# Will this change to a Trainium2 kernel pass its check?

The kernel runs 3 model parts in a row (loftr, citri, dsdec) on the 8 cores of one Trainium2 chip. It is written with Tile and Bass and kept as a source tree under src/, which a build step joins into one file. The check builds it, runs it in the instruction-level simulator with the race detector on, and compares the outputs with a reference. The source before the change passes.

## The change

~~~diff
--- a/src/citri/pool.py
+++ b/src/citri/pool.py
@@ -4,7 +4,7 @@
 from src.common.sync import wait
 from src.common.vectors import add_bias, of
 MEAN, SQUEEZE, EXCITE, ROWS = 0, 1, 3, (0, 3)
-def run(k, s):
+def run(k, s, piece):
     nc, v = k.nc, k.nc.vector
     ps = k.bank16(SQUEEZE)[:, 0:128]
     wait(v, s.pe(nc.tensor.transpose(ps, k["land_hsum"][:, :], k["ident"][:, :])))
@@ -20,10 +20,12 @@
     m = s.dve(v.scalar_tensor_tensor(k["mean16"][:, :], k["mean"][:, :], 1.0 / 1024, of(k, "citri_b_down0", 0, CHUNKS),
                                      ALU.mult, ALU.add))
     sq, ex = k.bank(SQUEEZE)[:, 0:1], k.bank(EXCITE)[:, 0:CHUNKS]
+    piece()
     wait(nc.tensor, m)
     m = chain(k, sq, [(k["w_sq"][:, c, :], k["mean16"][:, c:c + 1]) for c in range(CHUNKS)])
     wait(nc.scalar, s.pe(m))
     m = s.act(nc.scalar.activation(k["squeezed"][:, :], sq.to_broadcast([128, 128]), ACT.Relu, bias=of(k, "citri_b_sq0")))
+    piece()
     wait(nc.tensor, m)
     for c in range(CHUNKS):
         m = nc.tensor.matmul(ex[:, c:c + 1], k["w_ex"][:, 128 * c:128 * c + 128], k["squeezed"][:, 0:1], start=True, stop=True)
@@ -31,6 +33,7 @@
     m = s.dve(v.tensor_tensor(k["gate"][:, :], ex, of(k, "citri_b_ex0", 0, CHUNKS), ALU.add))
     wait(nc.scalar, m)
     m = s.act(nc.scalar.activation(k["gate"][:, :], k["gate"][:, :], ACT.Sigmoid))
+    piece()
     wait(v, m)
     return last, s.dve(v.tensor_tensor(k["gls"][:, :], k["gate"][:, :], of(k, "citri_ls0", 0, CHUNKS), ALU.mult))
 def rows(k, s):
--- a/src/dsdec/run.py
+++ b/src/dsdec/run.py
@@ -10,16 +10,14 @@
         cache.pieces(k, s, numbers, engines)
         warm.spin(k, spins, bank=cache.SPIN)
 def beside_states(k):
-    lists = cache.touched(range(4))
-    with Section(k, "cache_a", pe=lists["pe"] + " vec_rows2 b5", act=lists["act"], dve=lists["dve"] + " vecs2 b5") as s:
-        cache.pieces(k, s, range(4))
-        s.early(vectors.turn(k, s, vectors.SECOND, "vec_rows2", "vecs2", 5), "vecs2")
-        warm.spin(k, 9, bank=cache.SPIN)
+    with Section(k, "beside_states", pe="vec_rows2 ident ones b4 b5", dve="vecs2 b5") as s:
+        vectors.turn(k, s, vectors.SECOND, "vec_rows2", "vecs2", 5)
+        warm.spin(k, 8, bank=cache.SPIN)
 def turn_behind_norm(k):
-    with Section(k, "cache_b", pe="lat3 lat4 ident ones b3 b5 b6 b7", act="latT b7", dve="latT b5 b6") as s:
-        for i, engine, bank in ((7, "dve", 6), (8, "act", 7), (9, "dve", 5)):
+    with Section(k, "cache_b", pe="lat1 lat2 lat3 ident ones b3 b4 b5 b6 b7", act="latT b4 b7", dve="latT b5 b6") as s:
+        for i, engine, bank in ((3, "dve", 6), (4, "act", 7), (5, "dve", 5), (6, "act", 4)):
             cache.piece(k, s, i, engine, (), bank)
-        warm.spin(k, 3, bank=3)
+        warm.spin(k, 1, bank=3)
 def turn_uk(k):
     with Section(k, "dsdec_uk", pe="w_uk ident b6 b7", act="ukT b7", dve="ukT b6") as s:
         cache.keys_up(k, s)
@@ -29,13 +27,17 @@
 def query(k):
     with Section(k, "dsdec_query",
                  pe="ones land_hsum parts w_sq mean16 squeezed w_ex sqT ident hT1 w_qd0 w_qd1 w_kv qn ukT qnT qr "
-                    "b0 b1 b3 b4 b5 b6 b7",
-                 act="vecs2 squeezed gate xdT sqT qnT msg_q b1 b5 b6",
-                 dve="parts mean vecs2 mean16 gate gls y48 x48 xdT hT1 small qn kvs turns qc qs qr msg_q b0 b1 b3 b4 b7",
+                    "lat3 lat4 b0 b1 b2 b3 b4 b5 b6 b7",
+                 act="vecs2 squeezed gate xdT sqT qnT msg_q latT b1 b5 b6",
+                 dve="parts mean vecs2 mean16 gate gls y48 x48 xdT hT1 small qn kvs turns qc qs qr msg_q latT b0 b1 b3 b4 b5 b7",
                  pool="small half") as s:
-        last, gate = pool.run(k, s)
+        spare = iter(((7, "dve", 4), (8, "dve", 5), (9, "act", 6)))
+        def piece():
+            i, engine, bank = next(spare)
+            cache.piece(k, s, i, engine, (), bank)
+        last, gate = pool.run(k, s, piece)
         s.early(last, "w_down0 w_down1 w_down2 w_down3")
-        warm.spin(k, 6, bank=5)
+        warm.spin(k, 3, bank=2)
         absorb.run(k, s, *project.run(k, s, finish.kept(k, s, gate)))
 def wait_for_queries(k):
     lists = cache.touched(BESIDE_QUERIES)
--- a/src/loftr/keys.py
+++ b/src/loftr/keys.py
@@ -3,52 +3,61 @@
 from src.common.sync import wait
 from src.common.vectors import add_bias
 from src.loftr.config import CHUNKS, HEAD, ROWS, TAIL
-TILES = {"a": (0, ROWS), "b": (ROWS, TAIL)}
 BANKS = {"ka": 2, "kb": 3, "va": 4, "vb": 5}
+STATE = (0, 1, 6, 7)
+def groups(k, what):
+    return [(k.bank(BANKS[what])[TAIL * c:TAIL * c + TAIL, 0:128], slice(128 * c, 128 * c + 128)) for c in range(CHUNKS)]
 def project(k, s, what, ready):
-    first, rows = TILES[what[1]]
-    out, weight = k.bank(BANKS[what])[0:rows, :], k["w_" + what[0]]
+    weight = k["w_" + what[0]]
     wait(k.nc.tensor, *ready)
-    return s.pe(chain(k, out, [(k["hT"][:, c, first:first + rows], weight[:, c, :]) for c in range(CHUNKS)], start=False))
+    if what[1] == "a":
+        return s.pe(chain(k, k.bank(BANKS[what]), [(k["hT"][:, c, 0:ROWS], weight[:, c, :]) for c in range(CHUNKS)], start=False))
+    for c in range(CHUNKS):
+        for out, cols in groups(k, what):
+            m = k.nc.tensor.matmul(out, k["hT"][:, c, ROWS:ROWS + TAIL], weight[:, c, cols], start=False, stop=c == CHUNKS - 1)
+    return s.pe(m)
 def biases(k):
     for what, bank in BANKS.items():
-        rows = TILES[what[1]][1]
-        add_bias(k, k.bank(bank)[0:rows, :], "loftr_b_" + what[0], rows=rows)
+        if what[1] == "a":
+            add_bias(k, k.bank(bank), "loftr_b_" + what[0])
+        else:
+            for out, cols in groups(k, what):
+                add_bias(k, out, "loftr_b_" + what[0], rows=TAIL, cols=cols)
 def run(k, s, ready):
-    nc = k.nc
+    nc, v = k.nc, k.nc.vector
     done = {what: project(k, s, what, ready if what == "ka" else ()) for what in BANKS}
+    z = {"a": k.bank(BANKS["ka"]), "b": k.bank(BANKS["kb"])[:, 0:128]}
     low, expd, key = {}, {}, {}
-    for t, (_, rows) in TILES.items():
-        wait(nc.vector, done["k" + t])
-        low[t] = s.dve(nc.vector.tensor_scalar(k["km" + t][0:rows, :], k.bank(BANKS["k" + t])[0:rows, :], 0.0, None, ALU.min))
+    for t in "ab":
+        wait(v, done["k" + t])
+        low[t] = s.dve(v.tensor_scalar(k["km" + t][:, :], z[t], 0.0, None, ALU.min))
         wait(nc.scalar, low[t])
-        expd[t] = s.act(nc.scalar.activation(k["ke" + t][0:rows, :], k["km" + t][0:rows, :], ACT.Exp))
-    for t, (_, rows) in TILES.items():
-        wait(nc.vector, expd[t])
-        key[t] = s.dve(nc.vector.scalar_tensor_tensor(k["k" + t][0:rows, :], k.bank(BANKS["k" + t])[0:rows, :], 1.0,
-                                                      k["ke" + t][0:rows, :], ALU.add, ALU.max))
+        expd[t] = s.act(nc.scalar.activation(k["ke" + t][:, :], k["km" + t][:, :], ACT.Exp))
+    for t in "ab":
+        wait(v, expd[t])
+        key[t] = s.dve(v.scalar_tensor_tensor(k["k" + t][:, :], z[t], 1.0, k["ke" + t][:, :], ALU.add, ALU.max))
     wait(nc.scalar, done["va"])
     va = s.act(nc.scalar.copy(k["vxa"][:, :, 0:HEAD], k.bank(BANKS["va"]).rearrange("p (h e) -> p h e", e=HEAD)))
-    wait(nc.vector, done["vb"])
-    vb = s.dve(nc.vector.tensor_copy(k["vxb"][0:TAIL, :, 0:HEAD], k.bank(BANKS["vb"])[0:TAIL, :].rearrange("p (h e) -> p h e", e=HEAD)))
+    wait(v, done["vb"])
+    vb = s.dve(v.tensor_copy(k["vxb"][:, :, 0:HEAD], k.bank(BANKS["vb"])[:, 0:128].rearrange("p (h e) -> p h e", e=HEAD)))
     state(k, s, (key["a"], va), (key["b"], vb))
 def state(k, s, ready_a, ready_b):
-    nc = k.nc
-    out = [k.bank(b)[:, 0:260].rearrange("p (c n) -> p c n", c=2) for b in (0, 1)]
-    for t, ready in (("a", ready_a), ("b", ready_b)):
-        rows = TILES[t][1]
-        wait(nc.tensor, *ready)
-        for i in range(CHUNKS):
-            m = nc.tensor.matmul(out[i // 2][:, i % 2, :], k["k" + t][0:rows, 128 * i:128 * i + 128],
-                                 k["vx" + t][0:rows, 2 * i:2 * i + 2, :], start=t == "a" and i % 2 == 0,
-                                 stop=t == "b", skip_group_check=True)
-            if t == "b" and i % 2:
-                wait(nc.scalar if i == 3 else nc.vector, s.pe(m))
+    nc, out = k.nc, [k.bank(b)[:, 0:2 * (HEAD + 1)] for b in STATE]
+    wait(nc.tensor, *ready_a)
+    for i in range(CHUNKS):
+        nc.tensor.matmul(out[i], k["ka"][:, 128 * i:128 * i + 128], k["vxa"][:, 2 * i:2 * i + 2, :], start=True, stop=False)
+    wait(nc.tensor, *ready_b)
+    for i in range(CHUNKS):
+        rows = slice(TAIL * i, TAIL * i + TAIL)
+        m = nc.tensor.matmul(out[i], k["kb"][rows, :], k["vxb"][rows, :, :], start=False, stop=True)
+    m = s.pe(m)
     part = k["part"][:, :].rearrange("p (c n) -> p c n", c=CHUNKS)
-    for half in range(2):
+    wait(nc.vector, m)
+    wait(nc.scalar, m)
+    for i in (0, 2, 1, 3):
         for lo, cols in ((0, slice(0, 65)), (64, slice(65, 130))):
-            to, source = part[lo:lo + 64, 2 * half:2 * half + 2, :], out[half][lo:lo + 64, :, cols]
-            if half:
+            to, source = part[lo:lo + 64, i, :], out[i][lo:lo + 64, cols]
+            if i > 1:
                 s.act(nc.scalar.copy(to, source))
             else:
                 s.dve(nc.vector.tensor_copy(to, source))
--- a/src/loftr/norm_in.py
+++ b/src/loftr/norm_in.py
@@ -8,11 +8,12 @@
     a = norms.centre(k, s, outa, xa, k["stat_a"], root_a)
     b = norms.centre(k, s, outb, xb, k["stat_b"][0:SIDE], root_b)
     return a, b
-def turned(k, s, a, b, out, gain, bias, banks, ready_a, ready_b):
+def turned(k, s, a, b, out, gain, bias, banks, ready_a, ready_b, between=lambda: None):
     nc, marks = k.nc, []
     views = [k.bank16(bank)[:, 0:2 * TOKENS].rearrange("p (c t) -> p c t", c=2) for bank in banks]
     wait(nc.tensor, ready_a)
     turn.blocks(k, lambda c: views[c // 2][:, c % 2, 0:ROWS], a, range(4))
+    between()
     wait(nc.tensor, ready_b)
     for half, engine in enumerate((nc.vector, nc.scalar)):
         wait(engine, s.pe(turn.blocks(k, lambda c: views[half][:, c % 2, ROWS:TOKENS], b, (2 * half, 2 * half + 1), slice(0, SIDE))))
@@ -20,8 +21,8 @@
         affine = turn.affine_act if c > 1 else turn.affine_dve
         marks.append(affine(k, s, out[:, c, :], views[c // 2][:, c % 2, :], of(k, gain, c), of(k, bias, c)))
     return marks[1], marks[3]
-def first(k, s, a, b, *vectors):
+def first(k, s, a, b, vectors, between):
     for engine in (k.nc.scalar, k.nc.vector):
-        wait(engine, *vectors)
-    return turned(k, s, k["xna"], k["xnb"], k["hT"], "loftr_g_a", "loftr_b_a", (0, 1), a, b)
+        wait(engine, vectors)
+    return turned(k, s, k["xna"], k["xnb"], k["hT"], "loftr_g_a", "loftr_b_a", (0, 1), a, b, between)
 
--- a/src/loftr/plan.py
+++ b/src/loftr/plan.py
@@ -14,16 +14,16 @@
         Slot("land_state", (128, 8, LAND), BF16, w, 7392, "load", "state"),
         Slot("sx", (128, CHUNKS, 130), BF16, w, 11552, "load", "mix"),
         Slot("vxa", (128, HEADS, 65), BF16, w, 13600, "load", "keys"),
-        Slot("vxb", (128, HEADS, 65), BF16, w, 14656, "load", "keys"),
+        Slot("vxb", (128, 2, 65), BF16, w, 14656, "load", "keys"),
         Slot("ka", (128, 512), BF16, w, 15712, "keys", "keys"),
-        Slot("kb", (128, 512), BF16, w, 16736, "keys", "keys"),
+        Slot("kb", (128, 128), BF16, w, 16736, "keys", "keys"),
         Slot("mixT", (128, CHUNKS, TOKENS), BF16, w, 17760, "mix", "attn_out"),
         Slot("x2a", (128, 512), F32, w, 19136, "attn_out", "mlp"),
         Slot("x2b", (128, 512), F32, w, 21184, "attn_out", "mlp"),
         Slot("kma", (128, 512), F32, w, 23232, "keys", "keys"),
         Slot("kea", (128, 512), BF16, w, 25280, "keys", "keys"),
-        Slot("kmb", (128, 512), F32, w, 26304, "keys", "keys"),
-        Slot("keb", (128, 512), BF16, w, 28352, "keys", "keys"),
+        Slot("kmb", (128, 128), F32, w, 26304, "keys", "keys"),
+        Slot("keb", (128, 128), BF16, w, 28352, "keys", "keys"),
         Slot("qm", (128, CHUNKS, TOKENS), F32, w, 23232, "query", "query"),
         Slot("qe", (128, CHUNKS, TOKENS), BF16, w, 25984, "query", "query"),
         Slot("mixa", (128, 512), BF16, w, 23232, "mix", "mix"),
--- a/src/loftr/run.py
+++ b/src/loftr/run.py
@@ -8,26 +8,27 @@
 def front(k):
     with Section(k, "loftr_front",
                  pe="ones vec_rows tap_rows xna xnb hT ident pick bias w_k w_v ka kb vxa vxb b0 b1 b2 b3 b4 b5 b6 b7",
-                 act="primed half hT vecs kma kea kmb keb vxa part b1 b4",
-                 dve="xa xb stats statsb stat_a stat_b xna xnb vecs hT kma kmb kea keb ka kb vxb part b0 b2 b3 b5 b7",
+                 act="primed half hT vecs kma kea kmb keb vxa b1 b4 b6 b7",
+                 dve="xa xb stats statsb stat_a stat_b xna xnb vecs hT kma kmb kea keb ka kb vxb b0 b1 b2 b3 b5 b7",
                  pool="stat_a stat_b half") as s:
         warm.prime(k, s, ACT.Exp)
         warm.spin(k, 13, bank=6)
         normed = norm_in.normed(k, s, k["xa"][:, :], k["xb"][0:SIDE, :], k["xna"][:, :], k["xnb"][0:SIDE, :])
         early = vectors.turn(k, s, vectors.FIRST, "vec_rows", "vecs", 7)
+        warm.spin(k, 3, bank=6)
+        ready = norm_in.first(k, s, *normed, early, lambda: warm.spin(k, 2, bank=6))
         keys.biases(k)
         warm.spin(k, 3, bank=6)
-        ready = norm_in.first(k, s, *normed, early)
-        warm.spin(k, 2, bank=6)
-        s.early(vectors.turn(k, s, vectors.TAPS, "tap_rows", "taps", 7, early), "taps")
-        warm.spin(k, 2, bank=6)
         keys.run(k, s, ready)
+        s.early(("act", s.count["act"]), "part")
+        s.early(("dve", s.count["dve"]), "part")
+        s.early(vectors.turn(k, s, vectors.TAPS, "tap_rows", "taps", 5), "taps")
 def queries(k):
     with Section(k, "loftr_query", pe="hT w_q b2 b3", act="qm qe", dve="vecs b_q1 qm qe qT b2 b3") as s:
         query.run(k, s)
 def middle(k):
     with Section(k, "loftr_middle",
-                 pe="land_state ident sx qT mixa mixb mixT xa xb pick bias1 x2na x2nb h2T hidT xT_lo xT_hi un lat2 lat3 ones "
+                 pe="land_state ident sx qT mixa mixb mixT xa xb pick bias1 x2na x2nb h2T hidT xT_lo xT_hi un lat0 lat1 ones "
                     "b0 b1 b2 b3 b4 b5 b6 b7",
                  act="primed half sx mixT x2a x2b h2T hidT xT_hi edges cstat un hTc vecs2 latT b0 b1 b2 b3 b4 b5",
                  dve="sx inv mixa mixb mixT stats statsb stat_a stat_b x2na x2nb h2T x2a x2b ident taps diag_a xT_lo edges "
@@ -39,8 +40,10 @@
         def piece(*numbers, bank=None):
             for i in numbers:
                 pieces.append(cache.piece(k, s, i, "act", pieces[-1] if pieces else (), bank))
-        mixed = mix.run(k, s, state_in, lambda *read: (attn_out.start(k, *state_in, *read), piece(4), warm.spin(k, 2, bank=6)))
-        h2, x2 = attn_out.run(k, s, mixed, lambda: (warm.spin(k, 3, bank=6), piece(5), warm.spin(k, 3, bank=6)))
+        warm.spin(k, 4, bank=6)
+        mixed = mix.run(k, s, state_in, lambda *read: (attn_out.start(k, *state_in, *read), piece(0), warm.spin(k, 2, bank=6)))
+        h2, x2 = attn_out.run(k, s, mixed, lambda: (warm.spin(k, 3, bank=6), piece(1), warm.spin(k, 3, bank=6)))
+        warm.spin(k, 4, bank=4)
         hidden = mlp.up(k, s, h2)
         diag = taps.by_dve(k, s, 0)
         mlp.biases(k, x2)
@@ -58,7 +61,7 @@
         last = conv.convolve(k, s, 3)
         s.early(last, "diag_b")
         warm.spin(k, 3, bank=4)
-        piece(6, bank=2)
+        piece(2, bank=2)
         warm.spin(k, 3, bank=4)
         normed = conv.normed(k, s, first, last)
         s.early(normed[0], "b6 b7")
--- a/src/schedule.py
+++ b/src/schedule.py
@@ -47,15 +47,14 @@
 def first_layers(k):
     loads(k)
     loftr.front(k)
-    taps.by_pool(k, 2)
     gather(k, 0, k["land_state"][:, :, :], k["part"][:, :])
-    taps.by_pool(k, 3)
+    for c in (2, 3, 1):
+        taps.by_pool(k, c)
     k.stream.pause("land_state")
     lat = dsdec_load.cache(k)
-    k.stream.run("stream_loftr2", [lat[2], *loftr_load.weights(k, "w_mup", "w_mdown"), lat[3], lat[4]])
-    k.stream.run("stream_citri", citri_load.weights(k))
+    k.stream.run("stream_loftr2", loftr_load.weights(k, "w_mup", "w_mdown") + lat[2:4])
+    k.stream.run("stream_citri", citri_load.weights(k) + lat[4:5])
     loftr.queries(k)
-    taps.by_pool(k, 1)
     dsdec.beside_states(k)
     loftr.middle(k)
     dsdec.turn_behind_norm(k)
~~~

## Review

The diff moves cache pieces among cache_a, loftr_middle, cache_b and dsdec_query, adds spins on banks 4 and 6, and spreads the loftr state over banks 0, 1, 6 and 7. From src/loftr/run.py around its hunks: in what order does the code of loftr_middle run, and what do the Section lists declare?

~~~text
$ cat -n src/loftr/run.py | sed -n '1,80p'
1	from src.citri import conv, taps
2	from src.common import vectors, warm
3	from src.common.names import ACT
4	from src.common.sync import Section
5	from src.dsdec import cache
6	from src.loftr import attn_out, handover, keys, mix, mlp, norm_in, query, state
7	from src.loftr.config import SIDE
8	def front(k):
9	    with Section(k, "loftr_front",
10	                 pe="ones vec_rows tap_rows xna xnb hT ident pick bias w_k w_v ka kb vxa vxb b0 b1 b2 b3 b4 b5 b6 b7",
11	                 act="primed half hT vecs kma kea kmb keb vxa part b1 b4",
12	                 dve="xa xb stats statsb stat_a stat_b xna xnb vecs hT kma kmb kea keb ka kb vxb part b0 b2 b3 b5 b7",
13	                 pool="stat_a stat_b half") as s:
14	        warm.prime(k, s, ACT.Exp)
15	        warm.spin(k, 13, bank=6)
16	        normed = norm_in.normed(k, s, k["xa"][:, :], k["xb"][0:SIDE, :], k["xna"][:, :], k["xnb"][0:SIDE, :])
17	        early = vectors.turn(k, s, vectors.FIRST, "vec_rows", "vecs", 7)
18	        keys.biases(k)
19	        warm.spin(k, 3, bank=6)
20	        ready = norm_in.first(k, s, *normed, early)
21	        warm.spin(k, 2, bank=6)
22	        s.early(vectors.turn(k, s, vectors.TAPS, "tap_rows", "taps", 7, early), "taps")
23	        warm.spin(k, 2, bank=6)
24	        keys.run(k, s, ready)
25	def queries(k):
26	    with Section(k, "loftr_query", pe="hT w_q b2 b3", act="qm qe", dve="vecs b_q1 qm qe qT b2 b3") as s:
27	        query.run(k, s)
28	def middle(k):
29	    with Section(k, "loftr_middle",
30	                 pe="land_state ident sx qT mixa mixb mixT xa xb pick bias1 x2na x2nb h2T hidT xT_lo xT_hi un lat2 lat3 ones "
31	                    "b0 b1 b2 b3 b4 b5 b6 b7",
32	                 act="primed half sx mixT x2a x2b h2T hidT xT_hi edges cstat un hTc vecs2 latT b0 b1 b2 b3 b4 b5",
33	                 dve="sx inv mixa mixb mixT stats statsb stat_a stat_b x2na x2nb h2T x2a x2b ident taps diag_a xT_lo edges "
34	                     "cstats cstat un hTc vecs2 b0 b1 b2 b3 b4 b5",
35	                 pool="stat_a stat_b cstat half xT_lo xT_hi x48s") as s:
36	        state_in = state.run(k, s)
37	        warm.prime(k, s, ACT.Gelu_apprx_tanh)
38	        pieces = []
39	        def piece(*numbers, bank=None):
40	            for i in numbers:
41	                pieces.append(cache.piece(k, s, i, "act", pieces[-1] if pieces else (), bank))
42	        mixed = mix.run(k, s, state_in, lambda *read: (attn_out.start(k, *state_in, *read), piece(4), warm.spin(k, 2, bank=6)))
43	        h2, x2 = attn_out.run(k, s, mixed, lambda: (warm.spin(k, 3, bank=6), piece(5), warm.spin(k, 3, bank=6)))
44	        hidden = mlp.up(k, s, h2)
45	        diag = taps.by_dve(k, s, 0)
46	        mlp.biases(k, x2)
47	        y = {("a", 0): mlp.down(k, s, "a", 0, hidden), ("b", 0): mlp.down(k, s, "b", 0), ("a", 1): mlp.down(k, s, "a", 1)}
48	        _, low = handover.run(k, s, 0, y["a", 0], y["b", 0])
49	        y["b", 1] = mlp.down(k, s, "b", 1)
50	        s.early(("pe", s.count["pe"]), "w_o w_mup w_mdown")
51	        conv.convolve(k, s, 0, low, diag)
52	        turned, high = handover.run(k, s, 1, y["a", 1], y["b", 1])
53	        for half, ready in enumerate((low, high)):
54	            handover.kept(k, s, half, ready)
55	        first = conv.convolve(k, s, 1)
56	        s.early(first, "diag_a")
57	        conv.convolve(k, s, 2, high)
58	        last = conv.convolve(k, s, 3)
59	        s.early(last, "diag_b")
60	        warm.spin(k, 3, bank=4)
61	        piece(6, bank=2)
62	        warm.spin(k, 3, bank=4)
63	        normed = conv.normed(k, s, first, last)
64	        s.early(normed[0], "b6 b7")
65	        s.early(normed[1], "b6 b7")
66	        conv.turned(k, s, *normed)
67	        for mark in (turned, y["b", 1]):
68	            s.early(mark, "y0a y0b")
~~~

src/loftr/run.py shows the insertion point after attn_out.run on line 43, while act and dve both declare b4 on lines 32 to 34; banks 4 and 6 are not resolved there. Hazards named: a spin on bank 4 over unread data, front banks 6 and 7, partition-packed key groups, late part writes, lat slots, banks of the pieces in dsdec_query. What does src/loftr/attn_out.py hold in bank 4, and who reads it after the last wait?

~~~text
$ cat -n src/loftr/attn_out.py | sed -n '1,60p'
1	from src.common.matmul import chain
2	from src.common.sync import wait
3	from src.common.vectors import add_bias
4	from src.loftr import norm_in
5	from src.loftr.config import CHUNKS, ROWS, SIDE
6	TILES = {"a": (0, ROWS), "b": (ROWS, SIDE)}
7	BANKS = {"a": 4, "b": 5}
8	def start(k, *ready):
9	    nc = k.nc
10	    wait(nc.tensor, *ready)
11	    for t, (_, rows) in TILES.items():
12	        out = k.bank(BANKS[t])[0:rows, :]
13	        add_bias(k, out, "loftr_b_o", rows=rows)
14	        nc.tensor.matmul(out, k["ident"][0:rows, 0:rows], k["x" + t][0:rows, :], start=False, stop=False)
15	def run(k, s, mixed, meanwhile):
16	    nc, done = k.nc, {}
17	    for t, (first, rows) in TILES.items():
18	        out = k.bank(BANKS[t])[0:rows, :]
19	        for half in range(2):
20	            wait(nc.tensor, *([mixed[half]] if t == "a" else ()))
21	            terms = [(k["mixT"][:, c, first:first + rows], k["w_o"][:, c, :]) for c in range(CHUNKS)][2 * half:2 * half + 2]
22	            m = chain(k, out, terms, start=False, stop=half == 1)
23	        done[t] = s.pe(m)
24	    a, b = norm_in.normed(k, s, k.bank(BANKS["a"]), k.bank(BANKS["b"])[0:SIDE, :], k["x2na"][:, :], k["x2nb"][0:SIDE, :],
25	                          (done["a"],), (done["b"],))
26	    meanwhile()
27	    h2 = norm_in.turned(k, s, k["x2na"], k["x2nb"], k["h2T"], "loftr_g_m", "loftr_b_m", (0, 1), a, b)
28	    for t, ready in (("a", a), ("b", b)):
29	        rows = TILES[t][1]
30	        wait(nc.scalar, ready)
31	        m = s.act(nc.scalar.copy(k["x2" + t][0:rows, :], k.bank(BANKS[t])[0:rows, :]))
32	    return h2, m
~~~

src/loftr/attn_out.py puts the attention output of tile a in bank 4 (line 7); line 31 has the scalar engine copy bank 4 to x2a after turned has been issued, and run has no tensor wait on that copy. Following warm.spin of the added line in src/loftr/run.py: what does src/common/warm.py write into the named bank, and does it wait first?

~~~text
$ cat -n src/common/warm.py | sed -n '1,40p'
1	def spin(k, count, bank=7):
2	    one = k["ones"][:, 0:1]
3	    for _ in range(count):
4	        k.nc.tensor.matmul(k.bank(bank), one.to_broadcast([128, 128]), one.to_broadcast([128, 512]), start=True, stop=True)
5	def prime(k, s, func):
6	    return s.act(k.nc.scalar.activation(k["primed"][:, :], k["half"][:, :], func))
~~~

src/common/warm.py lines 1 to 4 hold no wait, and each pass overwrites all 128 rows and 512 columns of the bank. The spin on bank 4 can therefore meet the copy on line 31 of src/loftr/attn_out.py. From the diff's groups in src/loftr/keys.py: what are TAIL, the vxb fill, add_bias and the lat slots, which could make the build refuse first or a read come out unwritten?

~~~text
$ grep -rnE '\bTAIL\b|vxb|def add_bias|def bank|"lat|\blat\b|def early|def touched|PIECES|def chain' src
src/schedule.py:54:    lat = dsdec_load.cache(k)
src/schedule.py:55:    k.stream.run("stream_loftr2", [lat[2], *loftr_load.weights(k, "w_mup", "w_mdown"), lat[3], lat[4]])
src/common/sync.py:19:    def early(self, mark, names):
src/common/arena.py:8:    "latn": 27 * KB,
src/common/arena.py:9:    "latt": 30 * KB,
src/common/vectors.py:23:        Slot("bias1", (2, 512), BF16, "latt", 27648, "load", "mlp"),
src/common/vectors.py:34:def add_bias(k, out, name, i=0, rows=128, cols=slice(0, 512)):
src/common/matmul.py:1:def chain(k, out, terms, start=True, stop=True, shared=False):
src/common/kernel.py:14:    def bank(self, i):
src/common/kernel.py:17:    def bank16(self, i):
src/loftr/handover.py:3:from src.loftr.config import HALO, ROWS, SIDE, TAIL
src/loftr/handover.py:7:    left, right = ROWS + TAIL, ROWS + TAIL + HALO
src/loftr/config.py:1:ROWS, TAIL, HALO = 128, 32, 5
src/loftr/config.py:2:SIDE = TAIL + 2 * HALO
src/loftr/plan.py:17:        Slot("vxb", (128, HEADS, 65), BF16, w, 14656, "load", "keys"),
src/loftr/run.py:10:                 pe="ones vec_rows tap_rows xna xnb hT ident pick bias w_k w_v ka kb vxa vxb b0 b1 b2 b3 b4 b5 b6 b7",
src/loftr/run.py:12:                 dve="xa xb stats statsb stat_a stat_b xna xnb vecs hT kma kmb kea keb ka kb vxb part b0 b2 b3 b5 b7",
src/loftr/load.py:3:from src.loftr.config import HALO, ROWS, TAIL
src/loftr/load.py:6:    side = [(0, TAIL, rank * TAIL + 1024), (TAIL, HALO, (rank * ROWS + 1024 - HALO) % 1024),
src/loftr/load.py:7:            (TAIL + HALO, HALO, rank * ROWS + ROWS)]
src/loftr/load.py:16:    nc.gpsimd.memset(k["vxb"][:, :, 64:65], 1.0)
src/loftr/keys.py:5:from src.loftr.config import CHUNKS, HEAD, ROWS, TAIL
src/loftr/keys.py:6:TILES = {"a": (0, ROWS), "b": (ROWS, TAIL)}
src/loftr/keys.py:33:    vb = s.dve(nc.vector.tensor_copy(k["vxb"][0:TAIL, :, 0:HEAD], k.bank(BANKS["vb"])[0:TAIL, :].rearrange("p (h e) -> p h e", e=HEAD)))
src/dsdec/config.py:13:PIECES = (128, 128, 96)
src/dsdec/plan.py:6:    lat = [Slot(f"lat{b}", (128, PASTC, 512), BF16, "latn", 4096 * b, "load", "context") for b in range(SEQS)]
src/dsdec/plan.py:11:    return lat + pairs + [
src/dsdec/plan.py:12:        Slot("rot", (128, SEQS // 2, PASTC, 128), BF16, "latn", 24576, "load", "cache"),
src/dsdec/plan.py:13:        Slot("latT", (128, SEQS, LATC, 512), BF16, "latt", 0, "cache", "scores"),
src/dsdec/plan.py:14:        Slot("rotT", (128, SEQS // 2, 512), BF16, "latt", 24576, "cache", "scores"),
src/dsdec/run.py:7:LATS = " ".join(f"lat{b}" for b in range(6))
src/dsdec/run.py:19:    with Section(k, "cache_b", pe="lat3 lat4 ident ones b3 b5 b6 b7", act="latT b7", dve="latT b5 b6") as s:
src/dsdec/ffn.py:5:from src.dsdec.config import CHUNKS, EPS, HID, PAD, PART, PIECES, WIDTH
src/dsdec/ffn.py:49:    for n, size in enumerate(PIECES):
src/dsdec/ffn.py:54:    s.dve(v.tensor_copy(k["hidTd"][0:PIECES[2], 2, :], ps[0:PIECES[2], 2, :]))
src/dsdec/ffn.py:59:        for n, size in enumerate(PIECES):
src/dsdec/cache.py:5:PIECES = [(b, c) for b in range(SEQS) for c in range(0, LATC, 2)] + [(0, LATC), (2, LATC)]
src/dsdec/cache.py:7:    nc, (b, c) = k.nc, PIECES[i]
src/dsdec/cache.py:13:            source = k["rot"][:, b + x, n, :] if c == LATC else k[f"lat{b}"][:, n, 128 * (c + x):128 * (c + x) + 128]
src/dsdec/cache.py:16:    out = k["rotT"][:, b:b + count, :] if c == LATC else k["latT"][:, b, c:c + 2, :]
(51 lines in all)
~~~

The grep shows TAIL 32, a memset of the ones over all 128 partitions of vxb (src/loftr/load.py line 16), add_bias with rows and cols, and piece numbers that follow PIECES in src/dsdec/cache.py. From cache.piece in the diff: does src/dsdec/cache.py wait before the write into a bank, what does it mark, and what does touched list?

~~~text
$ cat -n src/dsdec/cache.py | sed -n '1,60p'
1	from src.common import warm
2	from src.common.sync import wait
3	from src.dsdec.config import LATC, OWN_HEADS, PASTC, SEQS
4	BANK, SPIN = {"dve": 6, "act": 7}, 4
5	PIECES = [(b, c) for b in range(SEQS) for c in range(0, LATC, 2)] + [(0, LATC), (2, LATC)]
6	def piece(k, s, i, engine, last=(), bank=None):
7	    nc, (b, c) = k.nc, PIECES[i]
8	    count = min(2, SEQS // 2 - b) if c == LATC else 2
9	    ps = k.bank16(bank or BANK[engine]).rearrange("p (x s e) -> p x s e", x=2, s=PASTC)[:, 0:count]
10	    wait(nc.tensor, *last)
11	    for x in range(count):
12	        for n in range(PASTC):
13	            source = k["rot"][:, b + x, n, :] if c == LATC else k[f"lat{b}"][:, n, 128 * (c + x):128 * (c + x) + 128]
14	            m = nc.tensor.transpose(ps[:, x, n, :], source, k["ident"][:, :])
15	    m = s.pe(m)
16	    out = k["rotT"][:, b:b + count, :] if c == LATC else k["latT"][:, b, c:c + 2, :]
17	    ps = ps.rearrange("p x s e -> p x (s e)")
18	    if engine == "act":
19	        wait(nc.scalar, m)
20	        return (s.act(nc.scalar.copy(out, ps)),)
21	    wait(nc.vector, m)
22	    return (s.dve(nc.vector.tensor_copy(out, ps)),)
23	def pieces(k, s, numbers, engines=("act", "dve"), spins=2):
24	    last = dict.fromkeys(engines, ())
25	    for n, i in enumerate(numbers):
26	        engine = engines[n % len(engines)]
27	        last[engine] = piece(k, s, i, engine, last[engine])
28	        warm.spin(k, spins, bank=SPIN)
29	    return last
30	def touched(numbers, engines=("act", "dve")):
31	    out = {"pe": {"ident", "ones", f"b{SPIN}"}}
32	    for n, i in enumerate(numbers):
33	        (b, c), engine = PIECES[i], engines[n % len(engines)]
34	        out["pe"] |= {"rot" if c == LATC else f"lat{b}", f"b{BANK[engine]}"}
35	        out.setdefault(engine, set()).update({"rotT" if c == LATC else "latT", f"b{BANK[engine]}"})
36	    return {engine: " ".join(sorted(names)) for engine, names in out.items()}
37	def keys_up(k, s, *ready):
38	    nc, marks = k.nc, []
39	    wait(nc.tensor, *ready)
40	    for h in range(OWN_HEADS):
41	        ps = k.bank16(BANK["act"] - h)[:, 0:512]
42	        for c in range(LATC):
43	            m = nc.tensor.transpose(ps[:, 128 * c:128 * c + 128], k["w_uk"][:, c, h, :], k["ident"][:, :])
44	        marks.append(s.pe(m))
45	    wait(nc.scalar, marks[1])
46	    s.act(nc.scalar.copy(k["ukT"][:, 0, :], k.bank16(BANK["act"])[:, 0:512]))
47	    wait(nc.vector, marks[1])
48	    s.dve(nc.vector.tensor_copy(k["ukT"][:, 1, :], k.bank16(BANK["act"] - 1)[:, 0:512]))
~~~

The same grep pointed to early in src/common/sync.py. From s.early and wait in the diff: does a Section order two engines inside itself, so that the spin on bank 4 would wait for the copy to x2a, or does an explicit wait alone do so?

~~~text
$ cat -n src/common/sync.py | sed -n '1,60p'
1	ENGINES = ("pe", "act", "dve", "pool")
2	def lines(tc):
3	    return {e: tc.alloc_semaphore(f"line_{e}") for e in ENGINES}
4	class Section:
5	    def __init__(self, k, name, **uses):
6	        self.k, self.uses, self.done = k, uses, {}
7	        self.count = dict.fromkeys(ENGINES, 0)
8	        self.guard = k.tc.tile_critical(name=name, done=self.done)
9	    def __enter__(self):
10	        self.guard.__enter__()
11	        return self
12	    def __exit__(self, *error):
13	        if error[0] is None:
14	            for e, names in self.uses.items():
15	                assert self.count[e], f"{e} has no mark"
16	                self.early((self.k.lines[e], self.count[e]), names)
17	            assert all(e in self.uses for e in ENGINES if self.count[e]), "an engine's tensors are not listed"
18	        return self.guard.__exit__(*error)
19	    def early(self, mark, names):
20	        mark = (self.k.lines.get(mark[0], mark[0]), mark[1]) if isinstance(mark[0], str) else mark
21	        self.done.setdefault(mark, []).extend(self.k[n][:] for n in names.split())
22	    def _mark(self, engine, inst):
23	        self.count[engine] += 1
24	        inst.then_inc(self.k.lines[engine], 1)
25	        return self.k.lines[engine], self.count[engine]
26	    def pe(self, inst):
27	        return self._mark("pe", inst)
28	    def act(self, inst):
29	        return self._mark("act", inst)
30	    def dve(self, inst):
31	        return self._mark("dve", inst)
32	    def pool(self, inst):
33	        return self._mark("pool", inst)
34	def wait(engine, *marks):
35	    for sem, count in marks:
36	        engine.wait_ge(sem, count)
~~~

src/dsdec/cache.py lines 9 to 22 show the tensor engine in a piece waiting on the marks in last alone, not on a bank, and the scalar or vector engine waiting for the piece's transposes; cache.touched gives the lists, and src/common/sync.py shows Section adding no wait between engines inside itself. From norm_in.turned in attn_out.run: do src/loftr/norm_in.py lines give the tensor engine any wait that follows the copy of bank 4, and what runs on the scalar engine ahead of it?

~~~text
$ cat -n src/loftr/norm_in.py | sed -n '1,30p'
1	from src.common import norms, turn
2	from src.common.sync import wait
3	from src.common.vectors import of
4	from src.loftr.config import EPS, ROWS, SIDE, TOKENS
5	def normed(k, s, xa, xb, outa, outb, ready_a=(), ready_b=()):
6	    root_a = norms.statistics(k, s, [xa], k["stats"], k["stat_a"][:, :], EPS, [ready_a])
7	    root_b = norms.statistics(k, s, [xb], k["statsb"][0:SIDE], k["stat_b"][0:SIDE, :], EPS, [ready_b])
8	    a = norms.centre(k, s, outa, xa, k["stat_a"], root_a)
9	    b = norms.centre(k, s, outb, xb, k["stat_b"][0:SIDE], root_b)
10	    return a, b
11	def turned(k, s, a, b, out, gain, bias, banks, ready_a, ready_b):
12	    nc, marks = k.nc, []
13	    views = [k.bank16(bank)[:, 0:2 * TOKENS].rearrange("p (c t) -> p c t", c=2) for bank in banks]
14	    wait(nc.tensor, ready_a)
15	    turn.blocks(k, lambda c: views[c // 2][:, c % 2, 0:ROWS], a, range(4))
16	    wait(nc.tensor, ready_b)
17	    for half, engine in enumerate((nc.vector, nc.scalar)):
18	        wait(engine, s.pe(turn.blocks(k, lambda c: views[half][:, c % 2, ROWS:TOKENS], b, (2 * half, 2 * half + 1), slice(0, SIDE))))
19	    for c in range(4):
20	        affine = turn.affine_act if c > 1 else turn.affine_dve
21	        marks.append(affine(k, s, out[:, c, :], views[c // 2][:, c % 2, :], of(k, gain, c), of(k, bias, c)))
22	    return marks[1], marks[3]
23	def first(k, s, a, b, *vectors):
24	    for engine in (k.nc.scalar, k.nc.vector):
25	        wait(engine, *vectors)
26	    return turned(k, s, k["xna"], k["xnb"], k["hT"], "loftr_g_a", "loftr_b_a", (0, 1), a, b)
~~~

From the diff, taps.by_pool for slice 1 moved ahead of loftr.queries in src/schedule.py: where are the diag slots, taps and w_q placed?

~~~text
$ grep -rnE 'diag_|by_pool|"taps"|"w_q"|"hT"|"qT"|x48s|"xT_lo"|"part"|"w_k"|"w_v"|latt?n?": ' src
src/citri/plan.py:10:        Slot("xT_lo", halves, BF16, w, 15712, "handover", "conv"),
src/citri/plan.py:12:        Slot("diag_a", (128, 2, TAPS, 256), BF16, "wa", 0, "taps", "conv"),
src/citri/plan.py:13:        Slot("diag_b", (128, 2, TAPS, 256), BF16, "diag", 0, "taps", "conv"),
src/citri/plan.py:34:        Slot("x48s", (128, HALF, KEPT), BF16, w, 24320, "handover", "conv"),
src/citri/conv.py:11:    x = k["xT_hi" if c > 1 else "xT_lo"][:, c % 2, :]
src/citri/taps.py:5:    return k["diag_a" if c < 2 else "diag_b"][:, c % 2]
src/citri/taps.py:6:def by_pool(k, c):
src/citri/taps.py:7:    with Section(k, f"citri_taps{c}", pool="ident taps " + ("diag_a" if c < 2 else "diag_b")) as s:
src/citri/taps.py:10:            taps = k["taps"][:, :].rearrange("p (j h c) -> p j h c", j=TAPS, h=2)[:, :, h, c:c + 1]
src/citri/taps.py:17:            m = k.nc.vector.tensor_scalar(diag(k, c)[:, j, 128 * h:128 * h + 128], k["ident"][:, :], k["taps"][:, tap:tap + 1],
src/schedule.py:15:ORDER = ["load", "norm_in", "keys", "cache", "query", "taps", "state", "mix", "attn_out", "mlp", "handover", "conv", "uk", "uk_out",
src/schedule.py:29:    k.stream.group("taps", nc.scalar, vectors.taps(k))
src/schedule.py:30:    k.stream.run("stream_loftr", loftr_load.weights(k, "w_k", "w_v", "w_q", "w_o") + dsdec_load.cache(k)[0:2])
src/schedule.py:50:    taps.by_pool(k, 2)
src/schedule.py:51:    gather(k, 0, k["land_state"][:, :, :], k["part"][:, :])
src/schedule.py:52:    taps.by_pool(k, 3)
src/schedule.py:58:    taps.by_pool(k, 1)
src/schedule.py:62:    rows_from_first(k, 2, flat(k, "x48"), flat(k, "x48s"))
src/common/arena.py:8:    "latn": 27 * KB,
src/common/arena.py:9:    "latt": 30 * KB,
src/common/vectors.py:18:        Slot("tap_rows", (128, 128), BF16, c, 3072, "load", "taps"),
src/common/vectors.py:21:        Slot("taps", (128, TAPS), F32, c, 3840, "load", "mlp"),
src/loftr/mix.py:11:            m = nc.tensor.matmul(k.bank(DEN)[0:rows, 8 * n + 2 * c:8 * n + 2 * c + 2], k["qT"][:, c, first:first + rows],
src/loftr/mix.py:26:            m = nc.tensor.matmul(k.bank(banks[c // 2])[0:rows, 130 * (c % 2):130 * (c % 2) + 130], k["qT"][:, c, first:first + rows],
src/loftr/handover.py:6:    nc, xT = k.nc, k["xT_hi" if half else "xT_lo"]
src/loftr/handover.py:27:    x = k["xT_hi" if half else "xT_lo"][:, :, HALO + 1:HALO + 97:2]
src/loftr/handover.py:28:    return s.pool(k.nc.gpsimd.tensor_copy(k["x48s"][:, 2 * half:2 * half + 2, :], x))
src/loftr/query.py:13:        m = chain(k, out[i // 2][:, i % 2, :], [(k["w_q"][:, j, 128 * i:128 * i + 128], k["hT"][:, j, :]) for j in range(CHUNKS)],
src/loftr/query.py:28:            s.dve(v.scalar_tensor_tensor(k["qT"][:, i, :], out[half][:, i % 2, :], k["b_q1"][:, i:i + 1], k["qe"][:, i, :],
src/loftr/norm_in.py:26:    return turned(k, s, k["xna"], k["xnb"], k["hT"], "loftr_g_a", "loftr_b_a", (0, 1), a, b)
src/loftr/plan.py:11:        Slot("hT", (128, CHUNKS, TOKENS), BF16, w, 4096, "norm_in", "query"),
src/loftr/plan.py:12:        Slot("qT", (128, CHUNKS, TOKENS), BF16, w, 5472, "query", "mix"),
src/loftr/plan.py:13:        Slot("part", (128, LAND), BF16, w, 6848, "keys", "state"),
src/loftr/plan.py:43:        Slot("w_q", (128, 4, 512), BF16, "wa", 0, "load", "query"),
src/loftr/plan.py:44:        Slot("w_k", (128, 4, 512), BF16, "wa", 4096, "load", "keys"),
src/loftr/plan.py:45:        Slot("w_v", (128, 4, 512), BF16, "wa", 8192, "load", "keys"),
src/loftr/run.py:22:        s.early(vectors.turn(k, s, vectors.TAPS, "tap_rows", "taps", 7, early), "taps")
src/loftr/run.py:33:                 dve="sx inv mixa mixb mixT stats statsb stat_a stat_b x2na x2nb h2T x2a x2b ident taps diag_a xT_lo edges "
src/loftr/run.py:35:                 pool="stat_a stat_b cstat half xT_lo xT_hi x48s") as s:
src/loftr/run.py:56:        s.early(first, "diag_a")
(43 lines in all)
~~~

src/loftr/norm_in.py lines 14 and 16 give the tensor engine waits on a and b alone, neither following the copy; diag_a starts at wa 0, where src/loftr/plan.py line 43 places w_q until query, and slice 1 is the second half of diag_a (src/citri/taps.py line 5). How does src/common/arena.py place w_q and diag_a, and does it make one wait for the other?

~~~text
$ cat -n src/common/arena.py | sed -n '1,70p'
1	from dataclasses import dataclass
2	from concourse import mybir
3	from src.common.names import F32, KB
4	REGIONS = {
5	    "const": 7 * KB + 512,
6	    "work": 32 * KB,
7	    "wa": 32 * KB,
8	    "latn": 27 * KB,
9	    "latt": 30 * KB,
10	    "cup": 32 * KB,
11	    "cdown": 32 * KB,
12	    "gate": 4 * KB,
13	    "diag": 11 * KB,
14	}
15	BANKS = 8
16	@dataclass(frozen=True)
17	class Slot:
18	    name: str
19	    shape: tuple
20	    dtype: object
21	    region: str
22	    at: int
23	    first: str
24	    last: str
25	    @property
26	    def nbytes(self):
27	        n = 4 if self.dtype == F32 else 2
28	        for d in self.shape[1:]:
29	            n *= d
30	        return -(-n // 32) * 32
31	def starts():
32	    out, at = {}, 0
33	    for name, size in REGIONS.items():
34	        out[name] = at
35	        at += size
36	    return out, at
37	def check(slots, order):
38	    base, total = starts()
39	    when = {name: i for i, name in enumerate(order)}
40	    spans = []
41	    for s in slots:
42	        assert s.at % 32 == 0 and s.at + s.nbytes <= REGIONS[s.region], f"{s.name} leaves region {s.region}"
43	        lo = base[s.region] + s.at
44	        spans.append((lo, lo + s.nbytes, when[s.first], when[s.last], s.name))
45	    for i, a in enumerate(spans):
46	        for b in spans[:i]:
47	            clash = a[0] < b[1] and b[0] < a[1] and a[2] <= b[3] and b[2] <= a[3]
48	            assert not clash, f"{a[4]} and {b[4]} share bytes while both are live"
49	    return base, total
50	class Memory:
51	    def __init__(self, nc, slots, order):
52	        base, total = check(slots, order)
53	        low = -(-nc._sbuf_addr_for_side("left") // 32) * 32
54	        nc.alloc_sbuf_tensor("arena", [128, total], mybir.dt.uint8)
55	        self.slots = {s.name: s for s in slots}
56	        assert len(self.slots) == len(slots), "two slots have one name"
57	        self.tensors = {s.name: nc.alloc_sbuf_tensor_at(s.name, list(s.shape), s.dtype, offset=low + base[s.region] + s.at)
58	                        for s in slots}
59	        self.banks = [nc.alloc_psum_tensor(f"bank{i}", [128, 512], F32) for i in range(BANKS)]
60	    def __getitem__(self, name):
61	        return self.tensors[name]
~~~

Bank 4 is fetched by k.bank, which the grep placed at line 14 of src/common/kernel.py. From that: does k.bank hand out one fixed PSUM tile per number, so that the spin and the copy touch the same bytes?

~~~text
$ cat -n src/common/kernel.py | sed -n '1,60p'
1	from src.common import sync
2	from src.common.arena import BANKS, Memory
3	from src.common.names import BF16
4	class Kernel:
5	    def __init__(self, tc, ins, outs, slots, order):
6	        self.tc, self.nc = tc, tc.nc
7	        self.ins, self.outs = ins, outs
8	        self.mem = Memory(tc.nc, slots, order)
9	        self.lines = sync.lines(tc)
10	    def __getitem__(self, name):
11	        if len(name) == 2 and name[0] == "b" and name[1].isdigit():
12	            return self.mem.banks[int(name[1])]
13	        return self.mem[name]
14	    def bank(self, i):
15	        assert i < BANKS
16	        return self.mem.banks[i][:]
17	    def bank16(self, i):
18	        return self.mem.banks[i][:].bitcast(BF16)
~~~

Line 15 of src/schedule.py lists query ahead of taps in ORDER, whereas the diff issues the slice 1 taps before loftr.queries; the grep showed no rule that turns ORDER into waits. From that hunk: how does src/schedule.py order the pool engine around loftr.queries and the taps?

~~~text
$ cat -n src/schedule.py | sed -n '1,75p'
1	from src import outputs
2	from src.citri import load as citri_load
3	from src.citri import plan as citri_plan
4	from src.citri import run as citri
5	from src.citri import taps
6	from src.common import consts, vectors
7	from src.common.exchange import follow, gather, open_links, rows_from_first, scatter
8	from src.common.stream import Stream
9	from src.dsdec import load as dsdec_load
10	from src.dsdec import plan as dsdec_plan
11	from src.dsdec import run as dsdec
12	from src.loftr import load as loftr_load
13	from src.loftr import plan as loftr_plan
14	from src.loftr import run as loftr
15	ORDER = ["load", "norm_in", "keys", "cache", "query", "taps", "state", "mix", "attn_out", "mlp", "handover", "conv", "uk", "uk_out",
16	         "up", "down", "pool", "kept", "project", "absorb", "own_gate", "fresh", "scores", "context", "citri_out", "y1_out",
17	         "mix_d", "merge", "ffn_up", "ffn_down", "end"]
18	def slots():
19	    return consts.slots() + vectors.slots() + loftr_plan.slots() + citri_plan.slots() + dsdec_plan.slots()
20	def loads(k):
21	    nc, table = k.nc, consts.tables(k.nc)
22	    consts.load_cast(k, table)
23	    k.rank = nc.partition_id()
24	    own, side = loftr_load.rows(k)
25	    k.stream.group("rows_own", nc.sync, own)
26	    k.stream.group("rows_side", nc.scalar, side)
27	    k.stream.group("vectors_early", nc.sync, vectors.rows(k, "vec_rows", vectors.EARLY))
28	    k.stream.group("bias_early", nc.scalar, vectors.bias_rows(k, "bias"))
29	    k.stream.group("taps", nc.scalar, vectors.taps(k))
30	    k.stream.run("stream_loftr", loftr_load.weights(k, "w_k", "w_v", "w_q", "w_o") + dsdec_load.cache(k)[0:2])
31	    k.stream.group("vectors_late", nc.sync, vectors.rows(k, "vec_rows2", vectors.LATE)
32	                   + vectors.bias_rows(k, "bias1", "bias2"))
33	    k.stream.group("tables", nc.sync, consts.rest(k, table) + dsdec_load.constants(k))
34	    loftr_load.fills(k)
35	def run(k):
36	    with k.tc.manual_schedule():
37	        k.stream = Stream(k)
38	        outputs.landings(k)
39	        landings = [k[n][:] for n in ("land_state", "land_hsum", "x48", "land_kept", "y48")] + [k.rows0, k.tail0]
40	        with open_links(k, landings, 6) as k.links:
41	            first_layers(k)
42	        landings = [k[n][:] for n in ("land_q", "land_k", "land_c", "land_m", "land_x", "land_h", "land_y")]
43	        with open_links(k, landings + [k.rows1], 8) as k.links:
44	            last_layer(k)
45	def flat(k, name):
46	    return k[name][:, :, :].rearrange("p c t -> p (c t)")
47	def first_layers(k):
48	    loads(k)
49	    loftr.front(k)
50	    taps.by_pool(k, 2)
51	    gather(k, 0, k["land_state"][:, :, :], k["part"][:, :])
52	    taps.by_pool(k, 3)
53	    k.stream.pause("land_state")
54	    lat = dsdec_load.cache(k)
55	    k.stream.run("stream_loftr2", [lat[2], *loftr_load.weights(k, "w_mup", "w_mdown"), lat[3], lat[4]])
56	    k.stream.run("stream_citri", citri_load.weights(k))
57	    loftr.queries(k)
58	    taps.by_pool(k, 1)
59	    dsdec.beside_states(k)
60	    loftr.middle(k)
61	    dsdec.turn_behind_norm(k)
62	    rows_from_first(k, 2, flat(k, "x48"), flat(k, "x48s"))
63	    outputs.send_y0(k, 4)
64	    for odd in range(2):
65	        k.nc.scalar.dma_start(out=k["y0p"][64 * odd:64 * odd + 64, :], in_=k["y0a"][odd::2, :])
66	    k.stream.run("stream_query", dsdec_load.early(k))
67	    citri.hidden(k)
68	    gather(k, 1, k["land_hsum"][:, :], k["msg_hsum"][:, :], "R p f -> S (R p) f")
69	    dsdec.fill(k, "hT1", "sqT", "q32", "p32")
70	    scatter(k, 3, k["land_kept"][:, :, :], k["y48s"][:, :, :])
71	    gather(k, 5, k["y48"][:, :, :], k["land_kept"][:, 0, :], last=True)
72	    k.stream.pause("y48")
73	    k.stream.run("stream_gate", dsdec_load.cache(k)[5:6] + dsdec_load.rotations(k) + citri_load.scale(k) + dsdec_load.middle(k))
74	def last_layer(k):
75	    dsdec.turn_uk(k)
~~~

src/common/arena.py lines 31 to 61 fix all places beforehand, so ORDER gives no waits; src/common/kernel.py line 16 hands out one fixed PSUM tensor per bank; src/schedule.py lines 35 to 61 run under manual_schedule, with the taps in call order. Does TAPS put slice 1 of diag_a beyond w_q, and which banks does pool name beside the moved pieces?

~~~text
$ grep -rnE 'TAPS =|TAPS, |^[A-Z, ]*BANKS? =|SQUEEZE|bank(16)?\([0-9A-Z]|bank=[0-9]' src
src/citri/pool.py:6:MEAN, SQUEEZE, EXCITE, ROWS = 0, 1, 3, (0, 3)
src/citri/pool.py:9:    ps = k.bank16(SQUEEZE)[:, 0:128]
src/citri/pool.py:12:    parts = k.bank(MEAN)[:, 0:8 * CHUNKS].rearrange("p (c r) -> p c r", r=8)
src/citri/pool.py:22:    sq, ex = k.bank(SQUEEZE)[:, 0:1], k.bank(EXCITE)[:, 0:CHUNKS]
src/citri/config.py:1:ROWS, HALO, TAPS = 128, 5, 11
src/citri/mlp.py:29:    nc, ps = k.nc, k.bank16(SUMS)[0:HIDDEN, 0:128]
src/citri/mlp.py:53:    ps = k.bank16(TURN)[:, 0:CHUNKS * KEPT].rearrange("p (c t) -> p c t", c=CHUNKS)
src/citri/plan.py:12:        Slot("diag_a", (128, 2, TAPS, 256), BF16, "wa", 0, "taps", "conv"),
src/citri/plan.py:13:        Slot("diag_b", (128, 2, TAPS, 256), BF16, "diag", 0, "taps", "conv"),
src/citri/conv.py:1:from src.citri.config import EPS, ROWS, TAPS, chunk
src/citri/conv.py:10:    nc, out = k.nc, k.bank(BANKS[c // 2])[:, 256 * (c % 2):256 * (c % 2) + 256]
src/citri/conv.py:20:    a = norms.centre(k, s, rows[0], k.bank(BANKS[0]), stat)
src/citri/conv.py:22:    b = s.act(nc.scalar.activation(rows[1], k.bank(BANKS[1]), ACT.Identity, bias=stat[:, 2:3], scale=stat[:, 1:2]))
src/citri/taps.py:8:        shape = [128, TAPS, 128]
src/citri/taps.py:10:            taps = k["taps"][:, :].rearrange("p (j h c) -> p j h c", j=TAPS, h=2)[:, :, h, c:c + 1]
src/common/warm.py:1:def spin(k, count, bank=7):
src/common/arena.py:15:BANKS = 8
src/common/vectors.py:9:TAPS = 11 * 8
src/common/vectors.py:55:    return [("tap_rows", k["tap_rows"][0:TAPS, :], k.ins["citri_taps0"][:, :].rearrange("j (c e) -> (j c) e", e=128))]
src/loftr/mix.py:11:            m = nc.tensor.matmul(k.bank(DEN)[0:rows, 8 * n + 2 * c:8 * n + 2 * c + 2], k["qT"][:, c, first:first + rows],
src/loftr/mix.py:16:        marks[t] = s.dve(v.tensor_scalar(k["inv"][0:rows, n, :], k.bank(DEN)[0:rows, 8 * n:8 * n + 8], 1e-6, None, ALU.add))
src/loftr/handover.py:4:BANKS = (2, 3)
src/loftr/handover.py:8:    ps = k.bank16(BANKS[half])[:, 0:512].rearrange("p (c t) -> p c t", c=2)
src/loftr/mlp.py:13:        out = k.bank(UP[i // 2])[:, 0:2 * TOKENS].rearrange("p (c t) -> p c t", c=2)
src/loftr/mlp.py:29:    out, cols = k.bank(DOWN[t, half])[0:rows, 0:256], slice(256 * half, 256 * half + 256)
src/loftr/state.py:5:BANK = 4
src/loftr/state.py:8:    out = k.bank(BANK)[:, 0:LAND]
src/loftr/run.py:15:        warm.spin(k, 13, bank=6)
src/loftr/run.py:19:        warm.spin(k, 3, bank=6)
src/loftr/run.py:21:        warm.spin(k, 2, bank=6)
src/loftr/run.py:22:        s.early(vectors.turn(k, s, vectors.TAPS, "tap_rows", "taps", 7, early), "taps")
src/loftr/run.py:23:        warm.spin(k, 2, bank=6)
src/loftr/run.py:42:        mixed = mix.run(k, s, state_in, lambda *read: (attn_out.start(k, *state_in, *read), piece(4), warm.spin(k, 2, bank=6)))
src/loftr/run.py:43:        h2, x2 = attn_out.run(k, s, mixed, lambda: (warm.spin(k, 3, bank=6), piece(5), warm.spin(k, 3, bank=6)))
src/loftr/run.py:60:        warm.spin(k, 3, bank=4)
src/loftr/run.py:61:        piece(6, bank=2)
src/loftr/run.py:62:        warm.spin(k, 3, bank=4)
src/loftr/attn_out.py:7:BANKS = {"a": 4, "b": 5}
src/loftr/attn_out.py:12:        out = k.bank(BANKS[t])[0:rows, :]
src/loftr/attn_out.py:18:        out = k.bank(BANKS[t])[0:rows, :]
(78 lines in all)
~~~

The lines give TAPS 11 (src/citri/config.py line 1), so slice 1 starts at 11 x 256 x 2 = 5632 bytes, past w_q's 4 x 512 x 2 = 4096; for pool the banks are MEAN 0, SQUEEZE 1, EXCITE 3, but project and absorb stay unsettled in the 40 lines printed. Does the check confirm a race on bank 4, or stop earlier on an open matter?

## Verdict

1. The change adds warm.spin(k, 4, bank=4) right after attn_out.run in src/loftr/run.py, before mlp.up.
2. Bank 4 then holds tile a of the attention output (src/loftr/attn_out.py line 7). Lines 28 to 31 have the scalar engine copy it to x2a, after turned and its scalar affines have been issued.
3. src/common/warm.py lines 2 to 4 write the whole bank with start=True and no wait. The last tensor waits ahead are for a and b (src/loftr/norm_in.py lines 14 and 16); neither follows the copy, and nothing between turned and the spin makes the tensor engine wait for its mark.
4. Before the change these four writes were absent from this point. Now k.bank gives the same fixed tensor to both (src/common/kernel.py line 16), and Section adds no wait between engines inside itself (src/common/sync.py). The tensor engine writes while the copy is pending: an unordered write and read.
5. Closed: slice 1 of diag_a starts at 5632, beyond w_q's 4096 bytes. The ones in vxb are filled on all partitions (src/loftr/load.py line 16). PIECES matches the new lat lists if LATC is 4, which was not read.
6. Open: banks of pieces in dsdec_query against project and absorb, partition-offset matmuls, stream order and a build cycle from the earlier taps. These weigh less than step 4; likely result, a data race on bank 4.

Forecast: data race.

## The check

~~~text
tile_stack_loftr_citri_dsdec.py: 49 modules, 1758 lines
E   concourse.bass_interp.WorkerRaceCondition: Worker process crashed during simulation: 1 (exit code 1), 2 (exit code 1), 3 (exit code 1), 4 (exit code 1), 5 (exit code 1), 6 (exit code 1), 7 (exit code 1), 8 (exit code 1)
E   Worker 1 raised bass_rust.PsumBankConflict: PSUM bank conflict (core 0): Activation READ(bank4) and the earlier PE WRITE(bank4) both use PSUM bank 4, partitions 0-31, and nothing orders them: the earlier instruction is PE instruction #198 and engine Activation is only synchronized with PE instructions through #194. Two engines may not access one 2048-byte PSUM bank within the same 32-partition quadrant at the same time, reads included and whether or not their bytes overlap (here partitions 0-127 on PE and 0-127 on Activation): the bank is one single-ported RAM per partition and the hardware does not arbitrate. On trn2 the NEFF runs to completion and NRT reports TRAINIUM_NC_ERROR_TYPE_PSUM_COLLISION (NRT_EXEC_COMPLETED_WITH_ERR, code 1004), a colliding read can return corrupted data and a colliding Activation or DVE write is mostly dropped; measured for every pairing of a PE write, an Activation read or write and a DVE read or write in one block, clean across quadrants and across banks. Order the two with a semaphore wait, or put them on different banks. (neuron-cc's scheduler fen
E   Prior Instruction I-818 :  PE Matmult out=[dt.float32@bank4_set:[[512, 128], [1, 512]]] in=[dt.bfloat16@timed_kernel/ones_102_set:[[2, 128], [0, 512]], dt.bfloat16@timed_kernel/ones_102_set:[[2, 128], [0, 128]]] start_tensor_calc=True stop_tensor_calc=True tile_size=(128, 128) tile_position=(0, 0)  layer=timed_kernel
E   Current Instruction I-812 : ACT TensorCopy wait:S[line_dve]>=48 out=[dt.float32@timed_kernel/x2a_126_set:[[512, 128], [1, 512]]] in=[dt.float32@bank4_set:[[512, 128], [1, 512]]]  update:S[line_act]++1 layer=timed_kernel
E   Prior WRITE AP: PhysicalAccessPattern(ap=[[512, 128], [1, 512]], offset=0, dtype=dt.float32, dynamic_ap_info=None, memref='bank4', memsetref='bank4_set', shape_register=None, bass_ap=None)
E   Current READ AP: PhysicalAccessPattern(ap=[[512, 128], [1, 512]], offset=0, dtype=dt.float32, dynamic_ap_info=None, memref='bank4', memsetref='bank4_set', shape_register=None, bass_ap=None)
E   Prior Instruction Traceback:
E     File "test_sim_stack_loftr_citri_dsdec.py", line 1161, in test_tile_stack_loftr_citri_dsdec
E       _rtest()
E     File "test_sim_stack_loftr_citri_dsdec.py", line 867, in test_tile_stack_loftr_citri_dsdec
E       _ret = tile_stack_loftr_citri_dsdec_kernel(tc, ins, outs)
E     File "src/main.py:18, in tile_stack_loftr_citri_dsdec_kernel
E       schedule__run(common_kernel__Kernel(tc, ins, outs, schedule__slots(), schedule__ORDER))
E     File "src/schedule.py:41, in schedule__run
E       schedule__first_layers(k)
E     File "src/schedule.py:59, in schedule__first_layers
E       loftr_run__middle(k)
E     File "src/loftr/run.py:46, in loftr_run__middle
E       common_warm__spin(k, 4, bank=4)
E     File "src/common/warm.py:4, in common_warm__spin
E       k.nc.tensor.matmul(k.bank(bank), one.to_broadcast([128, 128]), one.to_broadcast([128, 512]), start=True, stop=True)
E   Current Instruction Traceback:
E     File "test_sim_stack_loftr_citri_dsdec.py", line 1161, in test_tile_stack_loftr_citri_dsdec
E       _rtest()
E     File "test_sim_stack_loftr_citri_dsdec.py", line 867, in test_tile_stack_loftr_citri_dsdec
E       _ret = tile_stack_loftr_citri_dsdec_kernel(tc, ins, outs)
E     File "src/main.py:18, in tile_stack_loftr_citri_dsdec_kernel
E       schedule__run(common_kernel__Kernel(tc, ins, outs, schedule__slots(), schedule__ORDER))
E     File "src/schedule.py:41, in schedule__run
E       schedule__first_layers(k)
E     File "src/schedule.py:59, in schedule__first_layers
E       loftr_run__middle(k)
E     File "src/loftr/run.py:45, in loftr_run__middle
E       h2, x2 = loftr_attn_out__run(k, s, mixed, lambda: (common_warm__spin(k, 3, bank=6), piece(1), common_warm__spin(k, 3, bank=6)))
E     File "src/loftr/attn_out.py:31, in loftr_attn_out__run
E       m = s.act(nc.scalar.copy(k["x2" + t][0:rows, :], k.bank(loftr_attn_out__BANKS[t])[0:rows, :]))
E   (The other workers' errors are in this exception's `raised`, and on stderr.)
1 failed
~~~

## Finding the cause

The check confirms the race: the scalar copy at src/loftr/attn_out.py line 31 and the spin at src/loftr/run.py line 46 meet in bank 4. A spin on bank 6 already stands in the callback of line 45. Which banks do mlp.up, biases and down in src/loftr/mlp.py write, and what do they wait for?

~~~text
$ cat -n src/loftr/mlp.py | sed -n '1,45p'
1	from src.common.matmul import chain
2	from src.common.names import ACT, ALU
3	from src.common.sync import wait
4	from src.common.vectors import add_bias, of
5	from src.loftr.attn_out import TILES
6	from src.loftr.config import CHUNKS, HIDDEN, TOKENS
7	UP = (2, 3, 6, 0)
8	DOWN = {("a", 0): 1, ("b", 0): 4, ("a", 1): 5, ("b", 1): 7}
9	def up(k, s, ready):
10	    nc, marks = k.nc, []
11	    wait(nc.tensor, *ready)
12	    for i in range(HIDDEN):
13	        out = k.bank(UP[i // 2])[:, 0:2 * TOKENS].rearrange("p (c t) -> p c t", c=2)
14	        m = chain(k, out[:, i % 2, :], [(k["w_mup"][:, j, 128 * i:128 * i + 128], k["h2T"][:, j, :]) for j in range(CHUNKS)],
15	                  shared=True)
16	        if i % 2:
17	            wait(nc.scalar, s.pe(m))
18	            for h in (i - 1, i):
19	                marks.append(s.act(nc.scalar.activation(k["hidT"][:, h, :], out[:, h % 2, :], ACT.Gelu_apprx_tanh,
20	                                                        bias=of(k, "loftr_b_mup", h))))
21	    return marks
22	def biases(k, *ready):
23	    wait(k.nc.tensor, *ready)
24	    for (t, half), bank in DOWN.items():
25	        rows = TILES[t][1]
26	        add_bias(k, k.bank(bank)[0:rows, 0:256], "loftr_b_mdown", rows=rows, cols=slice(256 * half, 256 * half + 256))
27	def down(k, s, t, half, hidden=()):
28	    nc, (first, rows) = k.nc, TILES[t]
29	    out, cols = k.bank(DOWN[t, half])[0:rows, 0:256], slice(256 * half, 256 * half + 256)
30	    for i in range(HIDDEN):
31	        wait(nc.tensor, *hidden[i:i + 1])
32	        m = nc.tensor.matmul(out, k["hidT"][:, i, first:first + rows], k["w_mdown"][:, i, cols], start=False,
33	                             stop=i == HIDDEN - 1)
34	    wait(nc.vector, s.pe(m))
35	    return s.dve(nc.vector.tensor_tensor(k["y0" + t][0:rows, cols], out, k["x2" + t][0:rows, cols], ALU.add))
~~~

Bank 6 for the spin depends on its neighbours in src/loftr/mlp.py and on mix.run, which stands ahead with the other added spin. From mix.run in src/loftr/run.py: which banks does src/loftr/mix.py write, and is bank 6 read by another engine there?

~~~text
$ cat -n src/loftr/mix.py | sed -n '1,60p'
1	from src.common.names import ALU
2	from src.common.sync import wait
3	from src.loftr.config import CHUNKS, HEAD, ROWS, SIDE, TOKENS
4	TILES = {"a": (0, ROWS, (0, 1)), "b": (ROWS, SIDE, (2, 3))}
5	DEN, TURN = 5, (6, 0)
6	def denominators(k, s, ready):
7	    nc, v, marks = k.nc, k.nc.vector, {}
8	    wait(nc.tensor, *ready)
9	    for n, (t, (first, rows, _)) in enumerate(TILES.items()):
10	        for c in range(CHUNKS):
11	            m = nc.tensor.matmul(k.bank(DEN)[0:rows, 8 * n + 2 * c:8 * n + 2 * c + 2], k["qT"][:, c, first:first + rows],
12	                                 k["sx"][:, c, HEAD::HEAD + 1], start=True, stop=True)
13	        marks[t] = s.pe(m)
14	    wait(v, marks["b"])
15	    for n, (t, (_, rows, _)) in enumerate(TILES.items()):
16	        marks[t] = s.dve(v.tensor_scalar(k["inv"][0:rows, n, :], k.bank(DEN)[0:rows, 8 * n:8 * n + 8], 1e-6, None, ALU.add))
17	    for n, (t, (_, rows, _)) in enumerate(TILES.items()):
18	        wait(v, marks[t])
19	        marks[t] = s.dve(v.reciprocal(k["inv"][0:rows, n, :], k["inv"][0:rows, n, :]))
20	    return marks
21	def run(k, s, ready, meanwhile):
22	    nc, v, done = k.nc, k.nc.vector, {}
23	    inverse = denominators(k, s, ready)
24	    for t, (first, rows, banks) in TILES.items():
25	        for c in range(CHUNKS):
26	            m = nc.tensor.matmul(k.bank(banks[c // 2])[0:rows, 130 * (c % 2):130 * (c % 2) + 130], k["qT"][:, c, first:first + rows],
27	                                 k["sx"][:, c, :], start=True, stop=True)
28	            if c % 2:
29	                done[t, c // 2] = s.pe(m)
30	    for half in range(2):
31	        for n, (t, (_, rows, banks)) in enumerate(TILES.items()):
32	            num = k.bank(banks[half])[0:rows, 0:260].rearrange("p (h n) -> p h n", n=HEAD + 1)[:, :, 0:HEAD]
33	            inv = k["inv"][0:rows, n, 4 * half:4 * half + 4].unsqueeze(2).to_broadcast([rows, 4, HEAD])
34	            wait(v, done[t, half], inverse[t])
35	            out = k["mix" + t][0:rows, 256 * half:256 * half + 256].rearrange("p (h n) -> p h n", n=HEAD)
36	            done[t, half] = s.dve(v.tensor_tensor(out, num, inv, ALU.mult))
37	    meanwhile(inverse["a"], inverse["b"])
38	    marks = []
39	    for half, bank in enumerate(TURN):
40	        ps = k.bank16(bank)[:, 0:2 * TOKENS].rearrange("p (c t) -> p c t", c=2)
41	        wait(nc.tensor, done["a", half], done["b", half])
42	        for c in range(2):
43	            cols = slice(256 * half + 128 * c, 256 * half + 128 * c + 128)
44	            nc.tensor.transpose(ps[:, c, 0:ROWS], k["mixa"][:, cols], k["ident"][:, :])
45	            m = nc.tensor.transpose(ps[:, c, ROWS:TOKENS], k["mixb"][0:SIDE, cols], k["ident"][0:SIDE, 0:SIDE])
46	        m, out = s.pe(m), k["mixT"][:, 2 * half:2 * half + 2, :]
47	        wait(nc.scalar if half else v, m)
48	        marks.append(s.act(nc.scalar.copy(out, ps)) if half else s.dve(v.tensor_copy(out, ps)))
49	    return marks
~~~

src/loftr/mix.py lines 5 and 39 to 49 put a vector-engine read on bank 6 whose mark attn_out.run waits for on line 20; src/loftr/mlp.py line 7 gives bank 6 to a later tensor write by up. The patch moves the spin from bank 4 to bank 6. Does the check then pass, or does another access still meet an unordered one?

The message names an Activation read of bank 4, the copy to x2a at src/loftr/attn_out.py line 31, against a PE write of bank 4, the spin at src/loftr/run.py line 46, which the change added. Bank 4 still holds tile a of the attention output. The tensor engine reaches the spin after the transposes of turned, where it waits for marks a and b alone; the scalar engine has two affines of h2T to do ahead of the copy. The scalar engine is synchronized with PE through #194, and the spin's instruction is #198. The mark of the copy is not waited for before the spin; mlp.biases waits later, at src/loftr/mlp.py line 23, for the mark of the x2b copy, which the scalar engine issues after the x2a copy. The spin can therefore overwrite bank 4 before or during the copy.

~~~diff
--- a/src/loftr/run.py
+++ b/src/loftr/run.py
@@ -43,7 +43,7 @@
         warm.spin(k, 4, bank=6)
         mixed = mix.run(k, s, state_in, lambda *read: (attn_out.start(k, *state_in, *read), piece(0), warm.spin(k, 2, bank=6)))
         h2, x2 = attn_out.run(k, s, mixed, lambda: (warm.spin(k, 3, bank=6), piece(1), warm.spin(k, 3, bank=6)))
-        warm.spin(k, 4, bank=4)
+        warm.spin(k, 4, bank=6)
         hidden = mlp.up(k, s, h2)
         diag = taps.by_dve(k, s, 0)
         mlp.biases(k, x2)
~~~

The check likely passes: the spin writes bank 6, whose vector-engine read in mix.run was waited for in attn_out.run before the spins of the callback, and mlp.up writes bank 6 afterwards on the same tensor engine. The banks of the pieces in dsdec_query remain a part not read.

~~~text
tile_stack_loftr_citri_dsdec.py: 49 modules, 1758 lines
Relative error of output 0 in the simulator: 2.714e-03
Relative error of output 1 in the simulator: 3.326e-03
Relative error of output 2 in the simulator: 4.614e-03
1 passed
~~~

## Why

The added warm.spin(k, 4, bank=4) in src/loftr/run.py writes all of bank 4 from the tensor engine, while the scalar engine still has to copy tile a of the attention output from that bank to x2a (src/loftr/attn_out.py line 31). No tensor wait stands between turned and the spin, so no semaphore orders the spin after the copy. The check stopped with a PsumBankConflict naming that Activation read and the spin's PE write. Changing only this spin's bank to 6 made the check pass.

In the run that failed, the spin wrote bank 4 with no wait on the copy to x2a; in the source before the change and in the version that passed, the first bank 4 write issued after that copy is in mlp.biases, behind a wait for the later x2b copy on the same scalar engine.

Read before the verdict: src/loftr/run.py:1-80, src/loftr/attn_out.py:1-60, src/common/warm.py:1-40, src/dsdec/cache.py:1-60, src/common/sync.py:1-60, src/loftr/norm_in.py:1-30, src/common/arena.py:1-70, src/common/kernel.py:1-60, src/schedule.py:1-75.
